# Will this change to a Trainium2 kernel pass its check?

The kernel runs 3 model parts in a row (glmedge, zamba, falcon3) on the 8 cores of one Trainium2 chip. It is written with Tile and Bass and kept as a source tree under src/, which a build step joins into one file. The check builds it, runs it in the instruction-level simulator with the race detector on, and compares the outputs with a reference. The source before the change passes.

## The change

~~~diff
--- a/src/glmedge/finish.py
+++ b/src/glmedge/finish.py
@@ -8,7 +8,7 @@
         g.all_x2 = k.arena.tile(X2, [P, TILES, OWN], BF16, "x2")
     x2 = g.x2[i] = g.all_x2[:, i, :]
     k.nc.vector.tensor_tensor(x2, total, g.x1[i][:], ALU.add)
-    yield (1500, 1500, 3500)[i]
+    yield (1500, 5000, 2500)[i]
     send_turned(k, i, x2, k.vectors.own("g_a_zamba"))
     if i == TILES - 1:
         yield k.exchange.left(("b", i)) + 3000
--- a/src/zamba/chain.py
+++ b/src/zamba/chain.py
@@ -1,13 +1,15 @@
 from src.zamba.conv import convolve_states, convolve_values
-from src.zamba.decay import fades, step_sizes
+from src.zamba.decay import begin_steps, fades, step_sizes
 from src.zamba.link import links
 from src.zamba.mix import mix, values_by_token
 from src.zamba.out import turn_gated
 def decays_and_links(k, z, i):
     while i and i - 1 not in z.gated:
         yield 300
+    begin_steps(k, z, i)
+    yield 2500
     steps = step_sizes(k, z, i)
-    yield 4500
+    yield 2500
     fades(k, z, i, steps)
     yield 1000
     convolve_states(k, z, i)
@@ -19,7 +21,7 @@
     yield 1500
     with_dt = values_by_token(k, z, i)
     yield 1200
-    while i not in z.silu_z:
+    while i not in z.silu_z or i not in z.cross:
         yield 300
     mix(k, z, i, with_dt)
     yield 2000
--- a/src/zamba/decay.py
+++ b/src/zamba/decay.py
@@ -1,20 +1,21 @@
 from src.common.types import ACT, ALU, BF16, F32, P
 from src.zamba.config import HEADS
 from src.zamba.plan import DECAYS, FADE, STEPS
-def step_sizes(k, z, i):
+def begin_steps(k, z, i):
     nc = k.nc
-    x, e, dt = z.small(0, "dt_x"), z.small(1, "dt_e"), z.small(2 + i % 2, "dt")
+    x, e = z.x[i], z.e[i] = z.small(0, "dt_x"), z.small(1, "dt_e")
     nc.vector.scalar_tensor_tensor(x[:], z.steps[i], z.factor[i][:], z.bias, ALU.mult, ALU.add)
     nc.scalar.activation(e[:], x[:], ACT.Abs)
     k.tables.exp(e[:], e[:], scale=-1.0)
     k.tables.log(e[:], e[:], bias=1.0)
-    nc.vector.scalar_tensor_tensor(dt[:], x[:], 0.0, e[:], ALU.max, ALU.add)
-    log = z.small(4, "log_decay", BF16)
+def step_sizes(k, z, i):
+    nc = k.nc
+    dt, log = z.dt[i], z.log[i] = z.small(2 + i % 2, "dt"), z.small(4, "log_decay", BF16)
+    nc.vector.scalar_tensor_tensor(dt[:], z.x[i][:], 0.0, z.e[i][:], ALU.max, ALU.add)
     nc.vector.tensor_tensor(log[:], dt[:], z.rate, ALU.mult)
     steps = k.arena.tile(STEPS, [P, HEADS, P], BF16, "steps", i)
     later = k.consts.upto[:].unsqueeze(1).to_broadcast([P, HEADS, P])
     nc.vector.tensor_tensor(steps[:], later, log[:].unsqueeze(2).to_broadcast([P, HEADS, P]), ALU.mult)
-    z.dt[i], z.log[i] = dt, log
     return steps
 def fades(k, z, i, steps):
     nc, c = k.nc, k.consts
--- a/src/zamba/finish.py
+++ b/src/zamba/finish.py
@@ -6,9 +6,10 @@
 def finish(k, z, i, x2):
     nc = k.nc
     yield k.exchange.left(("a", i)) + (0, 3000, 0)[i] + 1500
+    factor = z.end_factor(i)
+    rstd_of_parts(k, factor[:], sums(k.exchange.a[i][:]), ALL_CHANNELS, EPS)
+    yield 1500
     total = add_parts(k, k.exchange.a[i][:])
-    factor = z.stat(3)
-    rstd_of_parts(k, factor[:], sums(k.exchange.a[i][:]), ALL_CHANNELS, EPS)
     if i == 0:
         z.all_x3 = k.arena.tile(X3, [P, TILES, OWN], BF16, "x3")
     x3 = z.x3[i] = z.all_x3[:, i, :]
--- a/src/zamba/inproj.py
+++ b/src/zamba/inproj.py
@@ -7,6 +7,7 @@
     nc = k.nc
     factor = z.factor[i] = z.stat(i)
     rstd_of_parts(k, factor[:], sums(k.exchange.b[i][:]), WIDTH, EPS)
+    yield 2500
     diagonal = k.arena.tile(DIAGONAL, [P, 2, P], BF16, "diagonal", i)
     nc.vector.tensor_scalar_mul(diagonal[:, 0, :], k.consts.ident[:], factor[:])
     nc.vector.scalar_tensor_tensor(diagonal[:, 1, :], k.consts.ident[:], factor[:], diagonal[:, 0, :], ALU.mult, ALU.subtract)
--- a/src/zamba/plan.py
+++ b/src/zamba/plan.py
@@ -4,7 +4,7 @@
 from src.common.types import ALU, BF16, F32, KT, P, TILES, TOKENS, WIDTH
 from src.zamba.config import ALL_CHANNELS, CHANNELS, GROUPS, HEADS, NAME, STATE, TAPS
 WZ, WVAL, WBC, WDT, WO = Place("zin", 0), Place("zin", 16384), Place("zin", 32768), Place("zin", 36864), Place("qkv", 0)
-SKIP = Place("const", 3936)
+SKIP, FACTORS = Place("const", 3936), Place("const", 4064, 32, TILES)
 U, INTER, TAPS_D, SKIP_D = (Place("temp_b", at) for at in (0, 3872, 14592, 19712))
 VAL_T, GATED = Place("temp_b", 4896), Place("temp_b", 4896)
 PUT, GET = Place("temp_b", 5920, 256, TILES), Place("temp_b", 6688)
@@ -17,12 +17,14 @@
     def __init__(self, k):
         self.k, self.w = k, k.of(NAME)
         self.put, self.get, self.decayed, self.factor, self.silu_z, self.dt, self.log = {}, {}, {}, {}, {}, {}, {}
-        self.fade, self.decays, self.cross, self.row, self.steps, self.u_bank, self.val_t, self.gated, self.mix_t = {}, {}, {}, {}, {}, {}, {}, {}, {}
+        self.fade, self.decays, self.cross, self.row, self.x, self.e, self.steps, self.u_bank, self.val_t, self.gated, self.mix_t = ({} for _ in range(11))
         self.x3 = {}
     def small(self, n, name, dtype=F32):
         return self.k.arena.tile(SMALL, [P, HEADS], dtype, name, n)
     def stat(self, n):
         return self.k.arena.tile(STATS, [P, 1], F32, "zstat", n)
+    def end_factor(self, i):
+        return self.k.arena.tile(FACTORS, [P, 1], F32, "end_factor", i)
     def parts(self, rank):
         group = rank // 2 * STATE
         starts = (rank * CHANNELS, ALL_CHANNELS + group, ALL_CHANNELS + GROUPS * STATE + group)
~~~

## Review

The diff moves the step sizes, the final factor and several yields, and adds a FACTORS place at byte 4064 of const. Which files and lines place tiles in const or other regions by offset?

~~~text
$ grep -rnE 'Place\(|def place|class Place' src
src/common/arena.py:20:class Place(NamedTuple):
src/common/stream.py:42:            at = Place(place.region, place.offset + first * columns * 2)
src/common/consts.py:4:AT = {name: Place("const", 256 * i) for i, name in enumerate(("ident", "upto", "after", "ones", "hide"))}
src/common/consts.py:5:EPSILONS = Place("const", 256 * len(AT))
src/common/vectors.py:4:RAW, TURNED, ROW, SPREAD = Place("const", 1344), Place("const", 1600), Place("const", 1728), Place("const", 2304)
src/common/vectors.py:5:PAIRS_RAW, PAIRS = Place("const", 4160), Place("const", 4192)
src/common/exchange.py:4:RING_A, RING_B = Place("ring_a", 0, 4128, 3), Place("ring_b", 0, 4128, 3)
src/common/exchange.py:5:SMALL = Place("small_x", 0)
src/common/residual.py:6:X1, ROUNDED, X2, X3 = Place("resid", 0, 1024, TILES), Place("resid", 3072, 512, TILES), Place("resid", 3072), Place("resid", 0)
src/common/residual.py:7:SENT, JUNK = Place("resid", 4608, 544, TILES), Place("resid", 6240)
src/common/residual.py:8:PARTIAL, TOTAL = Place("partial", 0, 4128, 2), Place("temp_a", 8192)
src/build.py:181:    def place(name):
src/zamba/plan.py:6:WZ, WVAL, WBC, WDT, WO = Place("zin", 0), Place("zin", 16384), Place("zin", 32768), Place("zin", 36864), Place("qkv", 0)
src/zamba/plan.py:7:SKIP = Place("const", 3936)
src/zamba/plan.py:8:U, INTER, TAPS_D, SKIP_D = (Place("temp_b", at) for at in (0, 3872, 14592, 19712))
src/zamba/plan.py:9:VAL_T, GATED = Place("temp_b", 4896), Place("temp_b", 4896)
src/zamba/plan.py:10:PUT, GET = Place("temp_b", 5920, 256, TILES), Place("temp_b", 6688)
src/zamba/plan.py:11:VAL_DT, MIX_T, DECAYED = Place("temp_b", 6944), Place("temp_b", 6944), Place("temp_b", 7968, 1024, 2)
src/zamba/plan.py:12:STEPS, FADE, CROSS = Place("temp_b", 10016), Place("temp_b", 10016), Place("temp_b", 12064)
src/zamba/plan.py:13:FACTOR_ROW, DIAGONAL, DECAYS = Place("temp_b", 12832, 512, 2), Place("temp_b", 13856), Place("temp_b", 14368)
src/zamba/plan.py:14:SILU_Z, SMALL, STATS = Place("temp_b", 20736, 1024, 2), Place("temp_b", 22784, 32, 5), Place("temp_b", 14464, 32, 4)
src/glmedge/plan.py:6:WQ, WK, WV = Place("qkv", 0), Place("qkv", 8192), Place("qkv", 12288)
src/glmedge/plan.py:7:WO, GATE, UP, DOWN = Place("wo", 0), Place("gate_up", 0), Place("gate_up", 24576), Place("down", 0)
src/glmedge/plan.py:8:X, X_OWN = Place("down", 0, 4096, TILES), Place("zin", 32768)
src/glmedge/plan.py:9:COS, SIN, GAIN, GAIN_RAW = (Place("const", at) for at in (3456, 3648, 3840, 3904))
src/glmedge/plan.py:10:STATS, FACTORS = Place("temp_b", 14080, 32, 16), Place("const", 4064, 32, TILES)
src/glmedge/plan.py:11:QK, TURNED_QK, BY_COS, BY_SIN = (Place("temp_b", at) for at in (0, 1536, 2304, 3072))
src/glmedge/plan.py:12:V, K_T, Q_T = Place("temp_b", 3840, 256, TILES), Place("temp_b", 4608), Place("temp_b", 5376, 512, 2)
src/glmedge/plan.py:13:PROBS, PROBS_T, MIXED = Place("temp_b", 6400, 1536, 2), Place("temp_b", 9472, 1536, 2), Place("temp_b", 12544, 512, TILES)
src/glmedge/plan.py:14:SILU, HID, HID_T = Place("temp_a", 0, 768, 2), Place("temp_a", 1536, 768, 4), Place("temp_a", 4608, 1536, 2)
src/falcon3/plan.py:5:WQ, WK, WV, WO = Place("gate_up", 0), Place("gate_up", 16384), Place("gate_up", 24576), Place("gate_up", 32768)
src/falcon3/plan.py:6:VALUES, KEYS_T = Place("down", 0), (Place("wo", 0), Place("down", 16384))
src/falcon3/plan.py:7:SEL, SEL_X, BY_ROW = Place("const", 3968), Place("const", 4000), Place("const", 4224)
src/falcon3/plan.py:8:KEYS = Place("temp_b", 0, 2048, 4), Place("temp_a", 0, 2048, 4)
src/falcon3/plan.py:9:BY_COS, BY_SIN, TURNED, V_NEW, PART = (Place("temp_a", at) for at in (0, 1024, 2048, 2560, 0))
src/falcon3/plan.py:10:Q_SPREAD, SCORES, PROBS = Place("temp_a", 4096), Place("temp_a", 4096), Place("temp_a", 5152)
src/falcon3/plan.py:11:X_T, OUT = Place("temp_a", 6144), Place("temp_a", 6144)
src/falcon3/plan.py:13:    Place("temp_a", at) for at in (7168, 7296, 7360, 7424, 7488, 7616, 7680, 7712, 5696)
src/falcon3/plan.py:15:ROWS_T, SENT = Place("temp_a", 7840), Place("temp_a", 3072)
src/falcon3/plan.py:52:            tile = self.tile(Place(VALUES.region, VALUES.offset + first * 1024), [P, 4, 2 * HEAD], BF16, f"values{first}")
~~~

The grep showed that src/glmedge/plan.py:10 already holds FACTORS at const 4064, step 32, the same bytes as the new zamba FACTORS, and that zamba SMALL has 5 slots. In what order does src/schedule.py run the sides that the change delays?

~~~text
$ cat -n src/schedule.py | sed -n '1,80p'
1	from concourse import mybir
2	from src.common.weave import Side, drain
3	from src.falcon3 import chain as falcon3_chain, keys, rope as falcon3_rope
4	from src.falcon3.plan import Falcon3
5	from src.glmedge import attention, finish as glmedge_finish, mlp, prologue, qkv, wo
6	from src.glmedge.plan import Glmedge
7	from src.zamba import chain, finish as zamba_finish, inproj, out
8	from src.zamba.plan import Zamba
9	ENGINES = {getattr(mybir.EngineType, name) for name in ("PE", "Activation", "DVE", "Pool", "SP")}
10	def loads(k, g, z, f):
11	    g.load_first()
12	    g.load_rest()
13	    for layer in (g, z, f):
14	        layer.load_vectors()
15	def attention_part(k, g):
16	    loom, due = k.loom, k.exchange.due
17	    loom.weave(prologue.first_norm(k, g, 0))
18	    attend = []
19	    for i in range(3):
20	        norm = Side(prologue.first_norm(k, g, i + 1) if i < 2 else iter(()))
21	        loom.weave(qkv.project(k, g, i), norm, *attend)
22	        drain(norm)
23	        if i == 0:
24	            g.load_own()
25	            k.vectors.load()
26	        attend.append(Side(attention.attend(k, g, i)))
27	    loom.until(lambda: attend[1].done, *attend[:2])
28	    loom.reach(due["a", 0])
29	    k.vectors.turn()
30	    k.stream.release(4)
31	    loom.weave(wo.attention_out(k, g, 0))
32	    norm = Side(wo.second_norm(k, g, 0))
33	    loom.until(lambda: norm.done, norm, attend[2])
34	    k.stream.release(4)
35	    loom.reach(due["a", 1], attend[2])
36	    loom.weave(wo.attention_out(k, g, 1), attend[2])
37	    norm = Side(wo.second_norm(k, g, 1))
38	    loom.until(lambda: norm.done and attend[2].done, norm, attend[2])
39	    def last_tile():
40	        yield k.exchange.left(("a", 2)) + 5000
41	        yield from wo.attention_out(k, g, 2, side=True)
42	        yield from wo.second_norm(k, g, 2)
43	    return Side(last_tile())
44	def mlp_part(k, g, z, f, last):
45	    loom = k.loom
46	    first, second = Side(mlp.factor(k, g, 0)), Side(mlp.factor(k, g, 1))
47	    loom.until(lambda: first.done, first, last)
48	    k.stream.need("gate and up")
49	    loom.stream.wait = 0
50	    loom.weave(mlp.gate_up(k, g, 0, (0, 1)), second, last)
51	    k.read_rank()
52	    z.load_weights()
53	    loom.until(lambda: last.done and second.done, second, last)
54	    z.make_constants()
55	    f.make_constants()
56	    sides, keys_0 = [], Side(keys.turn_keys(k, f, 0), 8000)
57	    for i in range(3):
58	        turned = Side(mlp.turn_hidden(k, g, i), 3000)
59	        if i < 2:
60	            loom.until(lambda: i + 1 in g.factor_m, *sides)
61	            loom.weave(mlp.gate_up(k, g, i + 1, (0,)), turned, keys_0, *sides)
62	        else:
63	            drain(keys_0)
64	            z.start()
65	            loom.until(lambda: 0 in z.row, *sides)
66	            k.stream.need("values")
67	            loom.weave(inproj.project_steps_and_states(k, z, 0), turned, *sides)
68	            loom.weave(inproj.project_values(k, z, 0, (0, 1)), turned, *sides)
69	        loom.until(lambda: turned.done, turned, *sides)
70	        k.stream.need("down")
71	        k.stream.rate = 190.0
72	        loom.weave(mlp.down(k, g, i), *sides)
73	        sides.append(Side(finished(k, g, z, i)))
74	        if i == 0:
75	            factor = Side(mlp.factor(k, g, 2))
76	            sides.append(factor)
77	        if i < 2:
78	            loom.weave(mlp.gate_up(k, g, i + 1, (1,)), keys_0, *sides)
79	    return sides
80	def finished(k, g, z, i):
~~~

The change splits step_sizes in the decay file into begin_steps and step_sizes. Which tiles does src/zamba/decay.py take and read, in full?

~~~text
$ cat -n src/zamba/decay.py | sed -n '1,60p'
1	from src.common.types import ACT, ALU, BF16, F32, P
2	from src.zamba.config import HEADS
3	from src.zamba.plan import DECAYS, FADE, STEPS
4	def step_sizes(k, z, i):
5	    nc = k.nc
6	    x, e, dt = z.small(0, "dt_x"), z.small(1, "dt_e"), z.small(2 + i % 2, "dt")
7	    nc.vector.scalar_tensor_tensor(x[:], z.steps[i], z.factor[i][:], z.bias, ALU.mult, ALU.add)
8	    nc.scalar.activation(e[:], x[:], ACT.Abs)
9	    k.tables.exp(e[:], e[:], scale=-1.0)
10	    k.tables.log(e[:], e[:], bias=1.0)
11	    nc.vector.scalar_tensor_tensor(dt[:], x[:], 0.0, e[:], ALU.max, ALU.add)
12	    log = z.small(4, "log_decay", BF16)
13	    nc.vector.tensor_tensor(log[:], dt[:], z.rate, ALU.mult)
14	    steps = k.arena.tile(STEPS, [P, HEADS, P], BF16, "steps", i)
15	    later = k.consts.upto[:].unsqueeze(1).to_broadcast([P, HEADS, P])
16	    nc.vector.tensor_tensor(steps[:], later, log[:].unsqueeze(2).to_broadcast([P, HEADS, P]), ALU.mult)
17	    z.dt[i], z.log[i] = dt, log
18	    return steps
19	def fades(k, z, i, steps):
20	    nc, c = k.nc, k.consts
21	    bank = k.arena.wide("exponents")
22	    for half in range(2):
23	        heads = steps[:, 4 * half : 4 * half + 4, :].rearrange("p h t -> p (h t)")
24	        nc.tensor.matmul(bank[:, 512 * half : 512 * half + 512], c.after[:], heads, start=True, stop=True)
25	    sums = k.arena.single("sums")
26	    for n, which in enumerate((c.after, c.upto, c.ones)):
27	        nc.tensor.matmul(sums[:, 8 * n : 8 * n + 8], which[:], z.log[i][:], start=True, stop=True)
28	    fade = z.fade[i] = k.arena.tile(FADE, [P, HEADS, P], BF16, "fade", i)
29	    k.tables.exp(fade[:].rearrange("p h t -> p (h t)"), bank[:])
30	    decays = z.decays[i] = k.arena.tile(DECAYS, [P, 3, HEADS], F32, "decays", i)
31	    k.tables.exp(decays[:].rearrange("p n h -> p (n h)"), sums[:, : 3 * HEADS])
~~~

The chain file holds waits that order blocks. Which conditions stand before each step of src/zamba/chain.py?

~~~text
$ cat -n src/zamba/chain.py | sed -n '1,60p'
1	from src.zamba.conv import convolve_states, convolve_values
2	from src.zamba.decay import fades, step_sizes
3	from src.zamba.link import links
4	from src.zamba.mix import mix, values_by_token
5	from src.zamba.out import turn_gated
6	def decays_and_links(k, z, i):
7	    while i and i - 1 not in z.gated:
8	        yield 300
9	    steps = step_sizes(k, z, i)
10	    yield 4500
11	    fades(k, z, i, steps)
12	    yield 1000
13	    convolve_states(k, z, i)
14	    yield 2500
15	    links(k, z, i)
16	def values_and_mix(k, z, i):
17	    yield 1200
18	    convolve_values(k, z, i)
19	    yield 1500
20	    with_dt = values_by_token(k, z, i)
21	    yield 1200
22	    while i not in z.silu_z:
23	        yield 300
24	    mix(k, z, i, with_dt)
25	    yield 2000
26	    turn_gated(k, z, i)
~~~

The in-projection gains a yield after the factor. What does src/zamba/inproj.py do before and after that yield?

~~~text
$ cat -n src/zamba/inproj.py | sed -n '1,70p'
1	from src.common.exchange import sums
2	from src.common.norms import rstd_of_parts
3	from src.common.types import ALU, BF16, F32, KT, P, WIDTH
4	from src.zamba.config import CHANNELS, EPS, HEADS, TAPS
5	from src.zamba.plan import DIAGONAL, FACTOR_ROW, SILU_Z, TILES_U
6	def factors(k, z, i):
7	    nc = k.nc
8	    factor = z.factor[i] = z.stat(i)
9	    rstd_of_parts(k, factor[:], sums(k.exchange.b[i][:]), WIDTH, EPS)
10	    diagonal = k.arena.tile(DIAGONAL, [P, 2, P], BF16, "diagonal", i)
11	    nc.vector.tensor_scalar_mul(diagonal[:, 0, :], k.consts.ident[:], factor[:])
12	    nc.vector.scalar_tensor_tensor(diagonal[:, 1, :], k.consts.ident[:], factor[:], diagonal[:, 0, :], ALU.mult, ALU.subtract)
13	    yield 1500
14	    bank = k.arena.single("factor_row")
15	    for part in range(2):
16	        nc.tensor.matmul(bank[:, :P], k.consts.ones[:], diagonal[:, part, :], start=part == 0, stop=part == 1)
17	    z.row[i] = k.arena.tile(FACTOR_ROW, [P, P], F32, "factor_row", i)
18	    nc.scalar.copy(z.row[i][:], bank[:, :P])
19	def to_tokens(k, z, i, row, tiles):
20	    count = tiles.stop - tiles.start
21	    raw = z.u_bank[i][tiles.start // (TILES_U - 1)][:, : count * P].rearrange("p (m f) -> p m f", m=count)
22	    out = z.u[:, tiles, TAPS - 1 + i * P : TAPS - 1 + i * P + P]
23	    k.nc.vector.tensor_tensor(out, raw, row[:].unsqueeze(1).to_broadcast([P, count, P]), ALU.mult)
24	def project_steps_and_states(k, z, i):
25	    nc = k.nc
26	    z.u_bank[i] = [k.arena.main(n, f"u{n}") for n in range(2)]
27	    bank = z.u_bank[i][1]
28	    z.steps[i] = bank[:, P : P + HEADS]
29	    for n in range(KT):
30	        k.stream.mark = nc.tensor.matmul(z.steps[i], k.exchange.operand(i, n), z.wdt[:, n, :], start=n == 0, stop=n == KT - 1).ins.name
31	        yield 50
32	    for n in range(KT):
33	        k.stream.mark = nc.tensor.matmul(bank[:, :P], z.wbc[:, n, :], k.exchange.operand(i, n), start=n == 0, stop=n == KT - 1).ins.name
34	        yield P
35	    to_tokens(k, z, i, z.row[i], slice(TILES_U - 1, TILES_U))
36	def project_values(k, z, i, tiles):
37	    bank = z.u_bank[i][0]
38	    for m in tiles:
39	        for n in range(KT):
40	            w = z.wval[n, m * P : m * P + P]
41	            to = bank[:, m * P : m * P + P]
42	            k.stream.mark = k.nc.tensor.matmul(to, w, k.exchange.operand(i, n), start=n == 0, stop=n == KT - 1).ins.name
43	            yield P
44	    if m == TILES_U - 2:
45	        to_tokens(k, z, i, z.row[i], slice(0, TILES_U - 1))
46	def project_gate(k, z, i):
47	    bank = k.arena.main(2, "z")
48	    for n in range(KT):
49	        to = bank[:, :CHANNELS]
50	        k.stream.mark = k.nc.tensor.matmul(to, k.exchange.operand(i, n), z.wz[n], start=n == 0, stop=n == KT - 1).ins.name
51	        yield CHANNELS
52	    z.silu_z[i] = k.arena.tile(SILU_Z, [P, CHANNELS], BF16, "silu_z", i)
53	    k.tables.silu(z.silu_z[i][:], bank[:, :CHANNELS], scale=z.factor[i][:])
~~~

src/schedule.py:46-79 runs finished sides during mlp.down and waits for row 0. How does the rest of src/schedule.py start values_and_mix and the zamba ends?

~~~text
$ cat -n src/schedule.py | sed -n '80,150p'
80	def finished(k, g, z, i):
81	    end = glmedge_finish.finish(k, g, i)
82	    while i not in g.x2:
83	        yield next(end)
84	    after = next(end, 0)
85	    yield k.exchange.left(("b", i)) + (4000, 9000, 5000)[i]
86	    yield from inproj.factors(k, z, i)
87	    if after:
88	        yield 1000
89	        yield from end
90	def zamba_part(k, g, z, f, sides):
91	    loom = k.loom
92	    turned = Side(keys.turn_keys(k, f, 1))
93	    ends, before = [turned], None
94	    def first_output():
95	        yield from zamba_finish.finish(k, z, 0, g.x2[0])
96	        yield 3000
97	        while not turned.done:
98	            yield 500
99	        falcon3_rope.spread_zero(k, f)
100	        yield from falcon3_chain.decode(k, f, z.x3[0])
101	    for i in range(3):
102	        rest = sides + ends
103	        if i:
104	            loom.until(lambda: i in z.row, *rest)
105	            loom.weave(inproj.project_steps_and_states(k, z, i), before, *rest)
106	        first = Side(chain.decays_and_links(k, z, i))
107	        if i:
108	            loom.weave(inproj.project_values(k, z, i, (0, 1)), before, first, *rest)
109	            loom.until(lambda: before.done, before, first, *rest)
110	            k.stream.need("out")
111	            loom.weave(out.project_out(k, z, i - 1), first, *rest)
112	            ends.append(Side(first_output() if i == 1 else zamba_finish.finish(k, z, i - 1, g.x2[i - 1])))
113	            rest = sides + ends
114	        loom.weave(inproj.project_values(k, z, i, (2, 3)), first, *rest)
115	        before = Side(chain.values_and_mix(k, z, i))
116	        k.stream.need("gate")
117	        loom.weave(inproj.project_gate(k, z, i), first, before, *rest)
118	        loom.until(lambda: first.done, first, before, *rest)
119	    loom.until(lambda: before.done, before, *ends)
120	    loom.weave(out.project_out(k, z, 2), *ends)
121	    k.root.store()
122	    ends.append(Side(zamba_finish.finish(k, z, 2, g.x2[2])))
123	    loom.until(lambda: all(side.done for side in sides + ends), *sides, *ends)
124	def run(k):
125	    g, z, f = Glmedge(k), Zamba(k), Falcon3(k)
126	    with k.tc.manual_schedule(engines=ENGINES):
127	        loads(k, g, z, f)
128	        sides = mlp_part(k, g, z, f, attention_part(k, g))
129	        f.load_weights()
130	        zamba_part(k, g, z, f, sides)
~~~

The order between the two halves of a chain depends on the weaving. How do Side and loom count time and yields in src/common/weave.py?

~~~text
$ cat -n src/common/weave.py | sed -n '1,80p'
1	COLUMNS_PER_NS = 1.5
2	class Side:
3	    def __init__(self, steps, wait=0):
4	        self.steps, self.wait, self.done = steps, wait, False
5	    def pass_time(self, ns):
6	        self.wait -= ns
7	        while not self.done and self.wait <= 0:
8	            wait = next(self.steps, None)
9	            self.done, self.wait = wait is None, wait or 0
10	    def drain(self):
11	        for _ in self.steps:
12	            pass
13	        self.done = True
14	def drain(*sides):
15	    for side in sides:
16	        side.drain()
17	class Loom:
18	    def __init__(self):
19	        self.clock, self.stream = 0, None
20	    def _pass_time(self, ns, sides):
21	        self.clock += ns
22	        for side in sides:
23	            side.pass_time(ns)
24	    def weave(self, main, *sides):
25	        for columns in main:
26	            ns = columns / COLUMNS_PER_NS
27	            self._pass_time(ns, sides)
28	            self.stream.pass_time(ns)
29	    def until(self, ready, *sides):
30	        while not ready():
31	            self._pass_time(250, sides)
32	    def reach(self, time, *sides):
33	        self.until(lambda: self.clock >= time, *sides)
~~~

values_by_token runs on its own side and may read the step size that the change now sets later. Which entries of dt, log, fade and cross does src/zamba/mix.py read?

~~~text
$ cat -n src/zamba/mix.py | sed -n '1,60p'
1	from src.common.transposes import turn
2	from src.common.types import ALU, BF16, P, TILES
3	from src.zamba.config import CHANNELS, HEAD, HEADS
4	from src.zamba.plan import DECAYED, GATED, INTER, TILES_U, VAL_DT
5	def scaled(k, out, values, factors, on=None):
6	    by_head = lambda v: v.rearrange("p (h e) -> p h e", h=HEADS)
7	    (on or k.nc.vector).tensor_tensor(by_head(out), by_head(values), factors.unsqueeze(2).to_broadcast([P, HEADS, HEAD]), ALU.mult)
8	def values_by_token(k, z, i):
9	    bank = k.arena.single("val", BF16)
10	    turn(k.nc, k.consts, bank[:].rearrange("p (n f) -> p n f", n=8), [z.val_t[i][:, m, :] for m in range(TILES_U - 1)])
11	    with_dt = k.arena.tile(VAL_DT, [P, CHANNELS], BF16, "val_dt", i)
12	    scaled(k, with_dt[:], bank[:, :CHANNELS], z.dt[i][:])
13	    return with_dt
14	def mix(k, z, i, with_dt):
15	    nc = k.nc
16	    both = k.arena.wide("mix")
17	    own, before = both[:, :CHANNELS], both[:, 512:]
18	    for m in range(TILES_U - 1):
19	        nc.tensor.matmul(own[:, m * P : m * P + P], z.val_t[i][:, m, :], z.skip_d[:, m, :], start=m == 0, stop=False, skip_group_check=True)
20	    for h in range(HEADS):
21	        at = slice(h * HEAD, h * HEAD + HEAD)
22	        nc.tensor.matmul(own[:, at], z.fade[i][:, h, :], with_dt[:, at], start=False, stop=h == HEADS - 1, skip_group_check=True)
23	    gated = z.gated[i] = k.arena.tile(GATED, [P, CHANNELS], BF16, "gated", i)
24	    if i:
25	        for j in range(i):
26	            nc.tensor.matmul(before, z.cross[i][:, j, :], z.decayed[j][:], start=j == 0, stop=j == i - 1)
27	        inter = k.arena.tile(INTER, [P, CHANNELS], BF16, "inter", i)
28	        scaled(k, inter[:], before, z.decays[i][:, 1, :])
29	        nc.vector.tensor_tensor(inter[:], own, inter[:], ALU.add)
30	        nc.vector.tensor_tensor(gated[:], inter[:], z.silu_z[i][:], ALU.mult)
31	    else:
32	        nc.vector.tensor_tensor(gated[:], own, z.silu_z[i][:], ALU.mult)
33	    if i < TILES - 1:
34	        for j in range(i):
35	            scaled(k, z.decayed[j][:], z.decayed[j][:], z.decays[i][:, 2, :], on=nc.gpsimd)
36	        z.decayed[i] = k.arena.tile(DECAYED, [P, CHANNELS], BF16, "decayed", i)
37	        scaled(k, z.decayed[i][:], with_dt[:], z.decays[i][:, 0, :], on=nc.gpsimd)
~~~

links writes cross, which the change adds as a condition of mix. What does src/zamba/link.py allocate and read?

~~~text
$ cat -n src/zamba/link.py | sed -n '1,60p'
1	from src.common.types import ALU, BF16, P
2	from src.zamba.config import HEADS
3	from src.zamba.plan import CROSS
4	def links(k, z, i):
5	    nc = k.nc
6	    bank = k.arena.single("cross")[:].rearrange("p (j f) -> p j f", j=4)
7	    for j in range(i + 1):
8	        nc.tensor.matmul(bank[:, j, :], z.put[j][:], z.get[i][:], start=True, stop=True)
9	    cross = z.cross[i] = k.arena.tile(CROSS, [P, 3, P], BF16, "cross", i)
10	    nc.vector.tensor_tensor(cross[:, i, :], bank[:, i, :], k.consts.upto[:], ALU.mult)
11	    if i:
12	        nc.vector.tensor_copy(cross[:, :i, :], bank[:, :i, :])
13	    nc.vector.tensor_tensor(z.fade[i][:], z.fade[i][:], cross[:, i, :].unsqueeze(1).to_broadcast([P, HEADS, P]), ALU.mult)
~~~

src/zamba/mix.py:26 reads cross only for i above 0 and :22 reads fade for each i. The new FACTORS bytes are the same as those in src/glmedge/plan.py:10. When are the glmedge factors read last in src/glmedge/mlp.py?

~~~text
$ cat -n src/glmedge/mlp.py | sed -n '1,70p'
1	from src.common.exchange import sums
2	from src.common.norms import rstd_of_parts
3	from src.common.residual import PARTIAL
4	from src.common.tables import SILU as SILU_SET
5	from src.common.transposes import turn
6	from src.common.types import ACT, ALU, BF16, CORES, KT, OWN, P, TILES, WIDTH
7	from src.glmedge.config import EPS, HIDDEN
8	from src.glmedge.plan import FACTORS, HID, HID_T, SILU
9	HALF, BLOCKS = HIDDEN // 2, HIDDEN // P
10	EACH = 4
11	def factor(k, g, i):
12	    yield k.exchange.left(("b", i)) + (0, 0, 6000)[i]
13	    g.factor_m[i] = g.stat(i, place=FACTORS)
14	    rstd_of_parts(k, g.factor_m[i][:], sums(k.exchange.b[i][:]), WIDTH, EPS)
15	def gate_up(k, g, i, halves):
16	    nc, pipe, factor = k.nc, k.pipe, g.factor_m[i]
17	    banks = {half: [k.arena.main(2 * half + n, "gate_up") for n in range(2)] for half in halves}
18	    silu = {half: k.arena.tile(SILU, [P, HALF], BF16, "silu", half) for half in halves}
19	    for half in halves:
20	        g.hid[i, half] = k.arena.tile(HID, [P, HALF], BF16, "hid", 2 * i + half)
21	    def evacuate():
22	        for count, half in enumerate(halves, 1):
23	            gate, up = banks[half]
24	            pipe.act(lambda: nc.scalar.activation(silu[half][:], gate[:, :HALF], ACT.Silu, scale=factor[:]))
25	            out = g.hid[i, half][:]
26	            pipe.dve(lambda: nc.vector.scalar_tensor_tensor(out, up[:, :HALF], factor[:], silu[half][:], ALU.mult, ALU.mult), after_act=count)
27	        finished = [factor, *(t for half in halves for t in (*banks[half], silu[half], g.hid[i, half]))]
28	        return {(pipe.by_act, len(halves)): [], (pipe.by_dve, len(halves)): finished}
29	    for first in range(0, KT, EACH):
30	        products = [
31	            (bank[:, :HALF], k.exchange.operand(i, n), w[n, slice(half * HALF, half * HALF + HALF)], n == 0, n == KT - 1)
32	            for n in range(first, first + EACH) for half in halves for bank, w in zip(banks[half], (g.gate, g.up))
33	        ]
34	        used = [k.exchange.b[i], *(t for w in (g.gate, g.up) for t in w.tiles_of(first, first + EACH))]
35	        if first + EACH < KT:
36	            pipe.piece(products, used + [bank for half in halves for bank in banks[half]])
37	        else:
38	            k.tables.use(SILU_SET)
39	            pipe.piece(products, used, evacuate)
40	        yield 2 * HALF * len(halves) * EACH
41	def turn_hidden(k, g, i):
42	    g.hid_t[i] = k.arena.tile(HID_T, [P, BLOCKS, P], BF16, "hid_t", i)
43	    for half in range(2):
44	        bank = k.arena.single("hid_t", BF16)[:].rearrange("p (n f) -> p n f", n=8)
45	        turn(k.nc, k.consts, bank, [g.hid[i, half][:, m * P : m * P + P] for m in range(BLOCKS // 2)])
46	        to = g.hid_t[i][:, half * BLOCKS // 2 : (half + 1) * BLOCKS // 2, :]
47	        (k.nc.scalar.copy if half else k.nc.vector.tensor_copy)(to, bank[:, : BLOCKS // 2, :])
48	        yield 500
49	def down(k, g, i):
50	    pipe, hid_t = k.pipe, g.hid_t[i]
51	    partial = k.arena.tile(PARTIAL, [P, CORES, OWN + 2], BF16, "partial", i)
52	    for c in range(4):
53	        bank = k.arena.main(2 + c % 2 if c < 2 or i == TILES - 1 else c % 2, "down")
54	        out = partial[:, 2 * c : 2 * c + 2, :OWN]
55	        products = [(bank[:], hid_t[:, m, :], g.down[m, slice(512 * c, 512 * c + 512)], m == 0, m == BLOCKS - 1) for m in range(BLOCKS)]
56	        evacuate = lambda: pipe.copy_out(c % 2, out, bank[:].rearrange("p (s c) -> p s c", s=2), [bank, partial])
57	        pipe.piece(products, [hid_t, *g.down.tiles], evacuate)
58	        yield 512 * BLOCKS
59	    k.exchange.scatter(("a", i), k.exchange.a[i][:, :, :OWN], partial[:, :, :OWN])
~~~

src/glmedge/mlp.py:13 allocates factor_m in FACTORS, last used by gate_up. src/falcon3/plan.py places SEL, SEL_X and BY_ROW around const 4064. What are their shapes in src/falcon3/plan.py, and do they reach 4064 to 4160?

~~~text
$ cat -n src/falcon3/plan.py | sed -n '1,80p'
1	from src.common.arena import Place
2	from src.common.stream import Weight
3	from src.common.types import ALU, BF16, P, WIDTH
4	from src.falcon3.config import BATCH, FIRST, HEAD, HEADS, NAME, STEP
5	WQ, WK, WV, WO = Place("gate_up", 0), Place("gate_up", 16384), Place("gate_up", 24576), Place("gate_up", 32768)
6	VALUES, KEYS_T = Place("down", 0), (Place("wo", 0), Place("down", 16384))
7	SEL, SEL_X, BY_ROW = Place("const", 3968), Place("const", 4000), Place("const", 4224)
8	KEYS = Place("temp_b", 0, 2048, 4), Place("temp_a", 0, 2048, 4)
9	BY_COS, BY_SIN, TURNED, V_NEW, PART = (Place("temp_a", at) for at in (0, 1024, 2048, 2560, 0))
10	Q_SPREAD, SCORES, PROBS = Place("temp_a", 4096), Place("temp_a", 4096), Place("temp_a", 5152)
11	X_T, OUT = Place("temp_a", 6144), Place("temp_a", 6144)
12	Q_T, K_NEW, DIAGONAL, P_NEW, MIX_T, FACTOR, STATS, SQUARES, PROBS_T = (
13	    Place("temp_a", at) for at in (7168, 7296, 7360, 7424, 7488, 7616, 7680, 7712, 5696)
14	)
15	ROWS_T, SENT = Place("temp_a", 7840), Place("temp_a", 3072)
16	class Falcon3:
17	    def __init__(self, k):
18	        self.k, self.w, self.keys = k, k.of(NAME), {}
19	    def tile(self, place, shape, dtype, name):
20	        return self.k.arena.tile(place, shape, dtype, name)
21	    def load_vectors(self):
22	        w, v = self.w, self.k.vectors
23	        v.pair("g_a_falcon", w["g_a"])
24	        for name in ("cos", "sin"):
25	            v.spread(name, w[name][0, :])
26	    def make_constants(self):
27	        nc = self.k.nc
28	        self.cos, self.sin = self.k.vectors.on_all("cos"), self.k.vectors.on_all("sin")
29	        nc.vector.memset(self.cos[96:, :], 1.0)
30	        nc.vector.memset(self.sin[96:, :], 0.0)
31	        self.by_row = self.tile(BY_ROW, [P, HEADS, 4, 4], BF16, "by_row")
32	        self.sel, self.sel_x = self.tile(SEL, [P, 4, 4], BF16, "sel"), self.tile(SEL_X, [P, 2, BATCH], BF16, "sel_x")
33	        self._ones(self.by_row, [[-16, HEADS], [-36, 4], [-1, 4]], 0)
34	        self._ones(self.sel, [[-36, 4], [-1, 4]], 0)
35	        self._ones(self.sel, [[-36, 4], [-1, 4]], -16, clear=False)
36	        self._ones(self.sel_x, [[-STEP * BATCH, 2], [-STEP, BATCH]], -FIRST)
37	    def _ones(self, tile, pattern, base, clear=True):
38	        if clear:
39	            self.k.nc.vector.memset(tile[:], 0.0)
40	        self.k.nc.gpsimd.affine_select(
41	            out=tile[:], in_=tile[:], compare_op=ALU.not_equal, fill=1.0, base=base, pattern=pattern, channel_multiplier=1
42	        )
43	    def load_weights(self):
44	        k, w = self.k, self.w
45	        self.wq, self.wk, self.wv = (
46	            Weight(k, at, f"f{name}", WIDTH, n, 2, "pair") for at, name, n in ((WQ, "wq", HEADS * HEAD), (WK, "wk", HEAD), (WV, "wv", HEAD))
47	        )
48	        for weight, name in ((self.wq, "w_q"), (self.wk, "w_k"), (self.wv, "w_v")):
49	            weight.add("falcon3 qkv", w[name])
50	        self.values = []
51	        for first in range(0, BATCH, 4):
52	            tile = self.tile(Place(VALUES.region, VALUES.offset + first * 1024), [P, 4, 2 * HEAD], BF16, f"values{first}")
53	            source = self.cached("v_past", slice(first, first + 4))
54	            k.stream.add("falcon3 values", tile, *((tile[:, b, :], source[:, b, :]) for b in range(4)))
55	            self.values.append(tile)
56	        self.wo = Weight(k, WO, "fwo", HEADS * HEAD, WIDTH, 1)
57	        self.wo.add("falcon3 out", w["w_o"])
58	    def cached(self, name, batches):
59	        return self.w[name][batches].rearrange("b o (p n) e -> p b (o n e)", p=P)
~~~

src/falcon3/plan.py:32 gives sel_x two columns of BATCH. What is BATCH?

~~~text
$ grep -rnE 'yield|arena\.(main|wide|single|pair)|exchange|lane|^BATCH|BATCH, |k\.small|^    def |^def ' src/falcon3
src/falcon3/mix.py:3:from src.falcon3.config import BATCH, CACHE, HEADS
src/falcon3/mix.py:6:def turn_probs(k, f, probs):
src/falcon3/mix.py:8:    bank = k.arena.single("fprobs_t", BF16)[:].rearrange("p (n f) -> p n f", n=8)
src/falcon3/mix.py:17:def spread_new(k, f, diagonal):
src/falcon3/mix.py:19:    spread = k.arena.single("p_new")
src/falcon3/mix.py:20:    nc.tensor.matmul(spread[:BATCH, :ROWS], f.sel[:].rearrange("p a b -> p (a b)"), diagonal[:], start=True, stop=True)
src/falcon3/mix.py:21:    p_new = f.tile(P_NEW, [BATCH, ROWS], BF16, "p_new_sb")
src/falcon3/mix.py:22:    nc.vector.tensor_copy(p_new[:], spread[:BATCH, :ROWS])
src/falcon3/mix.py:24:def mix(k, f, probs_t, p_new, v_new):
src/falcon3/mix.py:26:    out = k.arena.single("fmix")[:, : 2 * ROWS].rearrange("p (n r) -> p n r", n=2)
src/falcon3/handover.py:3:from src.falcon3.config import BATCH, FIRST, STEP
src/falcon3/handover.py:6:def pick_rows(k, f, x3):
src/falcon3/handover.py:8:    bank = k.arena.single("rows_t", BF16)[:].rearrange("p (n f) -> p n f", n=8)
src/falcon3/handover.py:15:def send_rows(k, f, rows, squares):
src/falcon3/handover.py:17:    total = k.arena.single("fsums")
src/falcon3/handover.py:27:    k.exchange.scatter("rows", k.exchange.small[:], sent[:])
src/falcon3/chain.py:8:def decode(k, f, x3):
src/falcon3/chain.py:10:    yield 3000
src/falcon3/chain.py:12:    yield k.exchange.left("rows")
src/falcon3/chain.py:14:    yield 2500
src/falcon3/chain.py:17:    yield 2500
src/falcon3/chain.py:19:    yield 1500
src/falcon3/chain.py:21:    yield 5000
src/falcon3/chain.py:23:    yield 1200
src/falcon3/chain.py:25:    yield 700
src/falcon3/chain.py:28:    yield 1000
src/falcon3/chain.py:31:    yield k.exchange.left("falcon3") + 1500
src/falcon3/chain.py:33:    yield 9000
src/falcon3/config.py:3:BATCH, HEADS, HEAD, CACHE = 16, 2, 256, 256
src/falcon3/rope.py:3:from src.falcon3.config import BATCH, HEAD, HEADS
src/falcon3/rope.py:5:def spread_zero(k, f):
src/falcon3/rope.py:8:def rotate(k, f, raw):
src/falcon3/rope.py:19:    v_new = f.tile(V_NEW, [BATCH, 2, P], BF16, "v_new")
src/falcon3/rope.py:22:def to_dimensions(k, f, out):
src/falcon3/rope.py:24:    bank = k.arena.single("fqk_t", BF16)[:].rearrange("p (n f) -> p n f", n=8)
src/falcon3/plan.py:4:from src.falcon3.config import BATCH, FIRST, HEAD, HEADS, NAME, STEP
src/falcon3/plan.py:17:    def __init__(self, k):
src/falcon3/plan.py:19:    def tile(self, place, shape, dtype, name):
src/falcon3/plan.py:21:    def load_vectors(self):
src/falcon3/plan.py:26:    def make_constants(self):
(78 lines in all)
~~~

BATCH is 16 at src/falcon3/config.py:3, so sel_x is 64 bytes, const 4000 to 4064, just short of FACTORS. Tile's own release rules and the coding of semaphores in lib/ were not read.

## Verdict

1. The change splits the step sizes, delays the diagonal, moves the send of tile 1 later and that of tile 2 sooner, takes the end factor before the sum and moves it from stat(3) to const 4064.
2. Const: sel_x ends at 4000 + 2*16*2 = 4064; PAIRS_RAW starts at 4160 = 4064 + 3*32. The glmedge FACTORS there are read by gate_up, emitted before zamba_part makes the end factors.
3. x and e: first.done (schedule.py:118) puts step_sizes(i) before begin_steps(i+1). Slots of dt alternate; log(i-1) is read in fades(i-1), also earlier. steps(i) still follows mix(i-1) through the gated guard.
4. dt: for tile 0 it is set 2500 after the start, while values_by_token follows project_values (2,3) plus 2700. Later tiles have project_out between as well.
5. mix needs the masked fade. The yields before links now sum to 8500 instead of 8000, beyond the 8192 of values and gate for tile 0; Side drops overshoot, so links come somewhat later than the sum. This risk weighs most: the new cross guard holds mix back, and first is stepped until done, so no loop hangs.
6. Row waits guard the delayed diagonal.
7. Open: Tile's release rules and sections in lib/ were not read; likely they treat the new order alike.

Forecast: passes.

## The check

~~~text
tile_stack_glmedge_zamba_falcon3.py: 48 modules, 1567 lines
Relative error of output 0 in the simulator: 4.297e-03
Relative error of output 1 in the simulator: 6.472e-03
Relative error of output 2 in the simulator: 7.220e-03
1 passed
~~~

## What the pass rests on

The check printed 1 passed, with output errors 4.297e-03, 6.472e-03 and 7.220e-03. The order of links before mix for tile 0 carries the most weight, as its two stages sit on separate sides with a narrow gap in time. Does the kernel go wrong when the guard on z.cross alone is taken away?

The guard in src/zamba/chain.py makes mix(i) wait until links(i) has multiplied z.fade[i] by the cross product and mask. Tile 0 reads fade but not cross in mix, so no missing key stops the build. After project_gate, the schedule's until loop steps by 250: without the guard values_and_mix(0) should reach mix at its second step, and decays_and_links(0) should reach links at its fourth. The matmuls of mix would then take the bare exponentials as written by fades, which are finite and initialized, and links would overwrite them later.

~~~diff
--- a/src/zamba/chain.py
+++ b/src/zamba/chain.py
@@ -21,7 +21,7 @@
     yield 1500
     with_dt = values_by_token(k, z, i)
     yield 1200
-    while i not in z.silu_z or i not in z.cross:
+    while i not in z.silu_z:
         yield 300
     mix(k, z, i, with_dt)
     yield 2000
~~~

Likely wrong values: the build and run should complete without a race or deadlock, output 0 should stay at 4.297e-03, and output 1 should fail the comparison with the reference, with output 2 likely wrong too since it starts from x3[0].

~~~text
tile_stack_glmedge_zamba_falcon3.py: 48 modules, 1567 lines
Relative error of output 0 in the simulator: 4.297e-03
Relative error of output 1 in the simulator: 2.605e-01
Relative error of output 2 in the simulator: 4.733e-01
E   AssertionError: relative error 2.604934e-01 > 2e-2 in output 1
E   assert 0.260493364586436 < 0.02
1 failed
~~~

## Why

In src/zamba/chain.py the change makes mix(i) wait for z.cross[i], which links(i) sets in src/zamba/link.py as it also multiplies z.fade[i] in place. mix(i) reads z.fade[i] in its matmuls, and for tile 0 it does not read z.cross. With the z.cross condition alone removed, the build and run completed, output 0 kept its error of 4.297e-03, and those of outputs 1 and 2 rose to 2.605e-01 and 4.733e-01. That mix(0) then came before links(0) follows from the yields; the run printed no order. The runs do not isolate the moved factor, the other delays or the split step sizes. In these sources, the versions whose yields or z.cross guard put links(0) ahead of mix(0) passed, and the one with the changed yields and no guard gave wrong values.

Read before the verdict: src/schedule.py:1-80, src/zamba/decay.py:1-60, src/zamba/chain.py:1-60, src/zamba/inproj.py:1-70, src/schedule.py:80-150, src/common/weave.py:1-80, src/zamba/mix.py:1-60, src/zamba/link.py:1-60, src/glmedge/mlp.py:1-70, src/falcon3/plan.py:1-80.
